# Will this change to a Trainium2 kernel pass its check?

The kernel runs 4 model parts in a row (eva02, gmlpl, whispd, pythia410) on the 8 cores of one Trainium2 chip. It is written with Tile and Bass and kept as a source tree under src/, which a build step joins into one file. The check builds it, runs it in the instruction-level simulator with the race detector on, and compares the outputs with a reference. The source before the change passes.

## The change

~~~diff
--- a/src/common/own.py
+++ b/src/common/own.py
@@ -1,8 +1,9 @@
 from src.common.section import wait
+from src.common.warm import warm
 def pick(k, n, b, a=16):
     wide, at = k.picks[a]
     return wide[:, at - a * b:at - a * b + a * n]
-def sum_rows(env, s, k, ps, land, rows, n, a, bias=None, residual=None, free=None, extra=None):
+def sum_rows(env, s, k, ps, land, rows, n, a, bias=None, residual=None, free=None, warmers=0):
     nc = env.nc
     halves, width = ps.shape[1], ps.shape[2]
     if not isinstance(residual, list):
@@ -12,6 +13,7 @@
     for h in range(halves):
         for i, (lhs, rhs) in enumerate(seeds):
             nc.tensor.matmul(ps[:, h, :], lhsT=lhs, rhs=rhs[:, h * width:(h + 1) * width], start=i == 0, stop=False)
+    warm(env, s, k, warmers)
     ticks = []
     for h in range(halves):
         for b in range(n):
--- a/src/eva02/ffn.py
+++ b/src/eva02/ffn.py
@@ -2,7 +2,7 @@
 from concourse.mybir import ActivationFunctionType as Act
 from src.common import shared_stats
 from src.common.section import wait
-from src.common.warm import prime
+from src.common.warm import prime, warm
 from src.eva02 import config as c
 class Gate:
     def __init__(self, env, s, p, k, w, pair_of, free=None):
@@ -62,7 +62,7 @@
     wait(env.nc.vector, mv_ready)
     for i in range(w.n):
         t = s.dve(env.nc.vector.tensor_scalar(out=w.hid[:, i, :], in0=w.hid[:, i, :], scalar1=w.mv[:, i, 0:1], scalar2=w.mv[:, i, 1:2], op0=Alu.subtract, op1=Alu.mult))
-    s.keep(t, w.mv)
+    s.keep(t, w.mv, w.hid)
     return t
 def norm_hidden(env, s, p, k, w, mv_ready, banks, free=None):
     nc, a = env.nc, env.arena
@@ -81,6 +81,7 @@
             wait(nc.vector, t)
             ready.append(s.dve(nc.vector.tensor_scalar(out=w.hidt[:, j, :], in0=ps, scalar1=p.cols2("g_hid", j), scalar2=p.cols2("b_hid", j), op0=Alu.mult, op1=Alu.add)))
     s.keep(t, w.hid)
+    warm(env, s, k, 2)
     s.keep(ready, w.hidt, *a.homes(banks))
     return ready
 def down_slot(env, s, p, w, i, pair, ready, free=None):
--- a/src/eva02/own.py
+++ b/src/eva02/own.py
@@ -26,11 +26,21 @@
 def low(env, s, w):
     t = s.pool(env.nc.gpsimd.tensor_tensor(out=w.xo[:], in0=w.x1[:], in1=high(w.x1), op=Alu.subtract))
     s.keep(t, w.x1, w.xo)
-def sum_ffn(env, s, p, k, w, pair):
+def sum_ffn(env, s, p, k, w, pair, whole):
     ps, eye = env.arena.pair(pair, 512, w.own), k.ident[:w.own, :w.own]
-    ticks = sum_rows(env, s, k, ps, w.land, w.own, w.n, 16, bias=p.brow[1][:], residual=[(eye, high(w.x1)), (eye, w.xo)])
-    s.keep(ticks[-1], w.land, p.brow[1], w.x1, w.xo, k.picks[16][0], k.ones, k.ident)
+    residual = [(eye, high(w.x1)), (eye, w.xo)] if whole else []
+    ticks = sum_rows(env, s, k, ps, w.land, w.own, w.n, 16, bias=p.brow[1][:], residual=residual, warmers=3 * whole)
+    s.keep(ticks[-1], w.land, p.brow[1], k.picks[16][0], k.ones)
+    if whole:
+        s.keep(ticks[-1], w.x1, w.xo, k.ident)
     return ps, ticks
+def add_residual(env, s, w, ps, ticks, pair):
+    for h in range(2):
+        cols = slice(h * 512, (h + 1) * 512)
+        wait(env.nc.vector, ticks[h])
+        t = s.dve(env.nc.vector.tensor_tensor(out=w.out[:, cols], in0=ps[:, h, :], in1=w.x1[:, cols], op=Alu.add))
+    s.keep(t, w.out, w.x1, env.arena.pairs[pair])
+    return t
 def copy_out(env, s, w, ps, ready, pair):
     for h in range(2):
         wait(env.nc.scalar, ready[h])
--- a/src/eva02/steps.py
+++ b/src/eva02/steps.py
@@ -118,25 +118,30 @@
         if 0 in slots:
             ps_done, mv = shared_stats.collect(env, s, k, w.st_all, w.mv, w.n, 6, c.EPS)
             s.keep(ps_done, pairs[3])
-            warm(env, s, k, 5)
+            warm(env, s, k, 8)
             ready = ffn.norm_hidden(env, s, p, k, w, mv, (4, 5, 6), ps_done)
             s.keep(s.now("act"), p.cols2.cols)
         used = {}
         for i in slots:
             used[i] = ffn.down_slot(env, s, p, w, i, i % 2, ready, used.get(i - 2))
-def norm_hidden(env, k, p, wave):
+def collect_hidden(env, k, p, wave):
     w = p.w[wave]
     with Section(env, f"eva_norm_{wave}") as s:
         done, mv = shared_stats.collect(env, s, k, w.st_all, w.mv, w.n, 6, c.EPS)
         s.keep(done, env.arena.pairs[3])
-        s.keep(ffn.normalize(env, s, w, mv), w.hid)
+        s.keep(mv, w.mv)
 def finish(env, k, p, wave, pair, norm, idle=0):
     w = p.w[wave]
     with Section(env, f"eva_out_{wave}") as s:
         warm(env, s, k, idle)
-        ps, ticks = own.sum_ffn(env, s, p, k, w, pair)
-        copied = own.copy_out(env, s, w, ps, norm.stats(s, ps, ticks, pair), pair)
-        norm.apply(s, w.out, copied)
+        whole = wave == "a"
+        ps, ticks = own.sum_ffn(env, s, p, k, w, pair, whole)
+        if whole:
+            done = own.copy_out(env, s, w, ps, norm.stats(s, ps, ticks, env.arena.pairs[pair]), pair)
+        else:
+            done = own.add_residual(env, s, w, ps, ticks, pair)
+            norm.stats(s, w.out[:].rearrange("p (h n) -> p h n", h=2), [done, None], w.out)
+        norm.apply(s, w.out, done)
 def store(env, w):
     for i in w.slots:
         t = c.ORDER[i]
--- a/src/gmlpl/enter.py
+++ b/src/gmlpl/enter.py
@@ -3,10 +3,10 @@
 class OwnNorm:
     def __init__(self, env, w):
         self.env, self.w = env, w
-    def stats(self, s, sums, ticks, pair):
+    def stats(self, s, sums, ticks, home):
         sums = [(sums[:c.OWN, 0, :], ticks[0]), (sums[:c.OWN, 1, :c.D - 512], ticks[1])]
         self.ready = row_stats(self.env, s, self.w.ln, sums, c.EPS)
-        s.keep(self.w.ln.read, self.env.arena.pairs[pair])
+        s.keep(self.w.ln.read, home)
         return self.w.ln.read
     def apply(self, s, x, ready):
         done = row_apply(self.env, s, self.w.ln, self.w.xn[:], x[:c.OWN, :c.D], [self.ready, ready])
--- a/src/gmlpl/steps.py
+++ b/src/gmlpl/steps.py
@@ -35,12 +35,14 @@
         done, mv = shared_stats.collect(env, s, k, w.st_all, w.mv, w.n, 6, c.EPS)
         s.keep(done, env.arena.pairs[3])
         spatial.norm_gate(env, s, p, w, mv)
-def mix(env, k, p, n):
+def mix(env, k, p, between):
     w, pairs = p.w["a"], env.arena.pairs
     with Section(env, "gmlp_mix_a") as s:
         ps_done, mv = shared_stats.collect(env, s, k, w.st_all, w.mv, w.n, 6, c.EPS)
         s.keep(ps_done, pairs[3])
-        env.fill.put(s, n, (7, 3))
+        between(s)
+        env.fill.put(s, 3, (7, 3, 2))
+        warm(env, s, k, 3)
         normed = spatial.norm_gate(env, s, p, w, mv)
         mixed = spatial.mix(env, s, p, k, w, (4, 5, 6), normed, ps_done)
         s.keep(mixed, pairs[2], pairs[3], w.u)
--- a/src/pythia410/cache.py
+++ b/src/pythia410/cache.py
@@ -2,7 +2,7 @@
 from src.common.section import wait
 from src.pythia410 import config as c
 CHUNKS = range(c.B // c.CHUNK)
-def turn_keys(env, s, p, k, chunks, banks, free=None):
+def turn_keys(env, s, p, k, chunks, banks, on_act, free=None):
     nc = env.nc
     done = []
     for n, i in enumerate(chunks):
@@ -14,7 +14,7 @@
         t = s.pe(tr)
         s.keep(t, kc, k.ident)
         dst = p.kt[:, i * c.CHUNK:(i + 1) * c.CHUNK, 0:c.PAST]
-        if n % 2:
+        if n in on_act:
             wait(nc.scalar, t)
             done.append(s.act(nc.scalar.copy(dst, ps)))
         else:
--- a/src/pythia410/load.py
+++ b/src/pythia410/load.py
@@ -12,10 +12,10 @@
     small = p.cols.loads() + [(p.cs, p.cs[:, i, :], env.ins["pythia410_" + n][0].partition_broadcast(c.B)) for i, n in enumerate(("cos", "sin"))]
     small += [(p.bqkv, p.bqkv[:, i, :], s("pythia410_b_" + n).unsqueeze(0)) for i, n in enumerate(("q", "k", "v"))]
     stream.load(small, [(p.wqkv, p.wqkv[:, :, i, :], by_k(env, n)) for i, n in enumerate(("q", "k", "v"))], [(p.wo, p.wo[:], s("pythia410_w_o"))], after=after)
-def ffn_weights(env, p, stream, after=None):
-    s = env.src
-    down = by_k(env, "down")
-    stream.load([(p.wup, p.wup[:], by_k(env, "up"))], *[[(p.wdown[h], p.wdown[h][:], down[:, :, h * 512:(h + 1) * 512])] for h in range(2)], after=after)
+def up(env, p, stream, after=None):
+    stream.load([(p.wup, p.wup[:], by_k(env, "up"))], after=after)
+def down(env, p, stream, h, after=None):
+    stream.load([(p.wdown[h], p.wdown[h][:], by_k(env, "down")[:, :, h * 512:(h + 1) * 512])], after=after)
 def bias_rows(env, p, stream):
     stream.load([(p.brow[i], p.brow[i][:], env.src("pythia410_b_" + n).unsqueeze(0)) for i, n in enumerate(("o", "down"))])
 
--- a/src/pythia410/plan.py
+++ b/src/pythia410/plan.py
@@ -14,8 +14,11 @@
         self.qd = zone.take("p_qd", [128, c.B, 2 * c.B])
         a["front"].rewind()
         self.vc = [a["front"].take(f"p_vc{i}", [128, n, c.COLS]) for i, n in enumerate(c.SPLIT)]
-        self.brow = [a["front"].take(f"p_brow{i}", [1, c.D]) for i in range(2)]
+        self.wdown = [None, a["front"].take("p_wdown1", [128, c.FK, c.D // 2])]
         assert a["front"].at <= env.gmlp_weights
+        a["front"].rewind(env.gmlp_positions[0])
+        self.wdown[0] = a["front"].take("p_wdown0", [128, c.FK, c.D // 2])
+        assert a["front"].at <= env.gmlp_positions[1]
         zone = a["side"]
         zone.rewind()
         t = zone.take
@@ -29,11 +32,9 @@
         vec = [(n, s("pythia410_" + n), 128) for n in ("g_a", "b_a", "g_m", "b_m", "b_up")]
         self.cols = Columns(env, zone, "p", 6, vec)
         assert zone.at <= env.whisp_kept
-        self.wdown = []
-        for i, (home, (start, end)) in enumerate(((a["front"], env.gmlp_positions), (zone, env.whisp_source))):
-            home.rewind(start)
-            self.wdown.append(home.take(f"p_wdown{i}", [128, c.FK, c.D // 2]))
-            assert home.at <= end
+        zone.rewind(env.whisp_source[0])
+        self.brow = [t(f"p_brow{i}", [1, c.D]) for i in range(2)]
+        assert zone.at <= env.whisp_source[1]
         zone.rewind(env.whisp_outputs)
         self.wup = t("p_wup", [128, c.KT, c.FF])
         self.hid = t("p_hid", [128, c.FK, c.B])
--- a/src/pythia410/steps.py
+++ b/src/pythia410/steps.py
@@ -2,9 +2,9 @@
 from src.common.section import Section
 from src.common.warm import prime, warm
 from src.pythia410 import attention, cache, output, project
-def turn_keys(env, k, p, chunks, banks=(4, 6)):
+def turn_keys(env, k, p, chunks, banks=(4, 6), on_act=(1,)):
     with Section(env, f"pythia_keys_{chunks[0]}") as s:
-        cache.turn_keys(env, s, p, k, chunks, banks)
+        cache.turn_keys(env, s, p, k, chunks, banks, on_act)
 def tokens(env, k, p, y, idle=0):
     with Section(env, "pythia_in") as s:
         warm(env, s, k, idle)
--- a/src/schedule.py
+++ b/src/schedule.py
@@ -9,7 +9,7 @@
 from src.eva02 import load as eload
 from src.eva02 import steps as eva
 from src.eva02.attention import Pipeline
-from src.eva02.ffn import LastSlot
+from src.eva02.ffn import LastSlot, normalize
 from src.eva02.pieces import Pieces as EvaPieces
 from src.eva02.plan import Plan as EvaPlan
 from src.gmlpl import config as gc
@@ -69,8 +69,7 @@
         eva.own_norm(env, k, e, "b", 2)
         m.gather(eb.xn[:], SPREAD, a=16)
     with meet(env, "a", ea.land[:]) as m:
-        eva.low(env, e, "b")
-        eva.down(env, k, e, "a")
+        eva.down(env, k, e, "a", idle=4)
         m.scatter(ea.part[:], a=16)
     wload.output_weights(env, w, stream, "co", after=ea.hidt)
     eva.gate(env, k, e, "b", [0])
@@ -90,40 +89,41 @@
         m.gather(ga.st_rows[:], STATS)
     wenter.residual_rows(env, w)
     eva.store(env, ea)
+    pload.values(env, q, stream, 0)
+    pload.down(env, q, stream, 0)
     gmlp.project_main(env, k, g, "a")
-    eva.norm_hidden(env, k, e, "b")
+    eva.collect_hidden(env, k, e, "b")
     EvaPieces(env, e, k, eb).down(env.fill)
-    with meet(env, "a", w.land[:, 0, :], ga.land[:], w.xb[:], eb.land[:], w.mg[:], gb.rows[:]) as m:
-        gmlp.mix(env, k, g, 5)
+    with meet(env, "a", w.land[:, 0, :], ga.land[:], w.xb[:], eb.land[:], env.y1[0:2], w.mg[:], gb.rows[:]) as m:
+        gmlp.mix(env, k, g, lambda s: normalize(env, s, eb, None))
         m.scatter(g.part3[:], whisp.TO_OWNERS, a=wc.OWN)
         gmlp.partials(env, k, g)
         m.scatter(ga.part[:], a=16)
-        eva.pieces(env, 1)
-        whisp.enter_rows(env, k, w, g.bout, 0)
+        whisp.enter_rows(env, k, w, g.bout, 1)
         m.gather(w.y1[:], whisp.TO_ALL)
-        eva.pieces(env, len(env.fill.left))
+        eva.pieces(env, len(env.fill.left), (7, 5))
         m.scatter(eb.part[:], a=16)
         gmlp.finish(env, k, g, "a", ea.out, 1)
-        pload.values(env, q, stream, 0, after=w.xb)
-        pload.keys(env, q, stream, pcache.CHUNKS)
+        m.gather(ga.out[:], TO_DRAM, a=16)
+        pload.keys(env, q, stream, pcache.CHUNKS, after=w.xb)
+        pload.values(env, q, stream, 1)
+        pload.down(env, q, stream, 1)
         whisp.self_attend(env, k, w)
         m.gather(w.mix[:], STATS)
         eva.finish(env, k, e, "b", 2, OwnNorm(env, gb))
         m.gather(gb.xn[:], SPREAD, a=16)
     enter = Enter(env, g, k, gb)
-    with meet(env, "a", env.y1[0:2], w.pays[:]) as m:
-        m.gather(ga.out[:], TO_DRAM, a=16)
+    with meet(env, "a", w.pays[:]) as m:
         whisp.cross_attend(env, k, w)
         m.scatter(w.pay[:], "R (S a) n -> S a R n", a=wc.OWN)
+    pload.attention_weights(env, q, stream, after=w.mixt)
+    pload.up(env, q, stream)
     gmlp.store(env, ga)
-    pload.attention_weights(env, q, stream, after=w.mixt)
-    pload.ffn_weights(env, q, stream)
+    pload.bias_rows(env, q, stream)
     with meet(env, "a", w.xn[:], gb.st_all[:]) as m:
         whisp.join(env, k, w, enter)
         m.gather(w.xn2[:], whisp.TO_ALL)
         m.gather(gb.st_rows[:], STATS)
-    pload.values(env, q, stream, 1)
-    pload.bias_rows(env, q, stream)
     pythia.turn_keys(env, k, q, pcache.CHUNKS[:3])
     eva.columns(env, k, q.cols)
     pcache.clear(env, q)
@@ -131,10 +131,10 @@
         whisp.feed_forward(env, k, w)
         m.scatter(w.pd[:], whisp.TO_OWNERS, a=wc.OWN)
         gmlp.norm_gate(env, k, g, "b")
+        pythia.turn_keys(env, k, q, pcache.CHUNKS[3:], (4, 5), (0, 1, 2))
         whisp.finish(env, k, w)
         m.gather(w.y2own[:], whisp.TO_ALL)
     pcache.tables(env, q)
-    pythia.turn_keys(env, k, q, pcache.CHUNKS[3:])
     GmlpPieces(env, g, k, gb).output(env.fill)
     eva.pieces(env, 3)
     with meet(env, "a", env.y0[2:5], gb.land[:], q.land[:, 0, :], env.y1[2:4], q.y[:]) as m:
--- a/src/whispd/cross_attention.py
+++ b/src/whispd/cross_attention.py
@@ -8,41 +8,41 @@
     nc, a = env.nc, env.arena
     stats = p.pay[:, c.COLS // 2:]
     out = a.bank(6, c.COLS, c.T).rearrange("p (h e) -> p h e", h=c.HEADS)
-    scored, expd, turned, copied = [], [], [], []
-    def scores(h):
+    scored, expd, turned, copied, valued = [], [], [], [], []
+    wait(nc.tensor, queries)
+    for h in range(c.HEADS):
         g, r = c.head_rows(h)
-        ps = a.pair(h % 2, 384, c.T)
-        wait(nc.tensor, queries, expd[h - 2] if h > 1 else None)
         for i in range(2):
-            mm = nc.tensor.matmul(ps[:, i, :], lhsT=p.q[g][r:r + 64, :], rhs=p.ckt[g][r:r + 64, i * 384:(i + 1) * 384], start=True, stop=True)
+            mm = nc.tensor.matmul(a.pair(h, 384, c.T)[:, i, :], lhsT=p.q[g][r:r + 64, :], rhs=p.ckt[g][r:r + 64, i * 384:(i + 1) * 384], start=True, stop=True)
         scored.append(s.pe(mm))
+    env.fill.put(s, 1, hold=True)
+    for h in range(c.HEADS):
+        ps = a.pair(h, 384, c.T)
         wait(nc.vector, scored[h])
         top = s.dve(nc.vector.tensor_reduce(out=stats[:, h:h + 1], in_=ps, axis=AX.XY, op=Alu.max, negate=True))
-        wait(nc.scalar, top, turned[h - 2] if h > 1 else None)
-        expd.append(s.act(nc.scalar.activation(out=p.cp[h % 2][:].rearrange("p (i n) -> p i n", i=2), in_=ps, func=Act.Exp, bias=stats[:, h:h + 1], accum_out=stats[:, 3 + h:4 + h])))
+        wait(nc.scalar, top)
+        expd.append(s.act(nc.scalar.activation(out=p.cp[h][:].rearrange("p (i n) -> p i n", i=2), in_=ps, func=Act.Exp, bias=stats[:, h:h + 1], accum_out=stats[:, 3 + h:4 + h])))
+    env.fill.settle(s)
     def turn(h):
-        pt = a.bank16(4 + h % 2, c.ST * c.T).rearrange("p (s t) -> p s t", s=c.ST)
-        wait(nc.tensor, expd[h], copied[h - 2] if h > 1 else None)
+        pt = a.bank16(2 * h, c.ST * c.T).rearrange("p (s t) -> p s t", s=c.ST)
+        wait(nc.tensor, expd[h])
         for i in range(c.ST):
-            tr = nc.tensor.transpose(pt[:, i, :], p.cp[h % 2][:, i * 128:(i + 1) * 128], k.ident[:c.T, :c.T])
+            tr = nc.tensor.transpose(pt[:, i, :], p.cp[h][:, i * 128:(i + 1) * 128], k.ident[:c.T, :c.T])
         turned.append(s.pe(tr))
         wait(nc.vector, turned[h], valued[h - 2] if h > 1 else None)
         copied.append(s.dve(nc.vector.tensor_copy(p.cpt[h % 2][:], pt)))
-    valued = []
     def values(h):
         wait(nc.tensor, copied[h])
         for i in range(c.ST):
             mm = nc.tensor.matmul(out[:, h, :], lhsT=p.cpt[h % 2][:, i, :], rhs=p.cv[:, i, h * 64:(h + 1) * 64], start=i == 0, stop=i == c.ST - 1)
         valued.append(s.pe(mm))
-    scores(0), scores(1)
-    env.fill.put(s, 1)
-    turn(0), scores(2), values(0), turn(1), values(1), turn(2), values(2)
+    turn(0), turn(1), values(0), turn(2), values(1), values(2)
     wait(nc.vector, expd)
     r = s.dve(nc.vector.reciprocal(p.sum[:], stats[:, 3:6]))
     wait(nc.vector, r, valued[-1])
     done = s.dve(nc.vector.tensor_tensor(out=p.pay[:, :c.COLS // 2].bitcast(BF16).rearrange("p (h e) -> p h e", h=c.HEADS), in0=out, in1=p.sum[:].unsqueeze(2).to_broadcast([c.T, c.HEADS, 64]), op=Alu.mult))
     s.keep(valued[-1], *p.q, *p.ckt, p.cv, *p.cp, *p.cpt, k.ident)
-    s.keep(done, p.pay, p.sum, *a.pairs)
+    s.keep(done, p.pay, p.sum, *a.pairs[:4])
     return done
 def join(env, s, p, beside):
     nc = env.nc
--- a/src/whispd/plan.py
+++ b/src/whispd/plan.py
@@ -78,9 +78,9 @@
         zone.rewind(start)
         self.mg = t("w_mg", [c.HALF, 8, c.COLS])
         zone.rewind(start)
-        self.cp = [t(f"w_cp{h}", [c.T, c.SRC]) for h in range(2)]
+        self.cp = [t(f"w_cp{h}", [c.T, c.SRC]) for h in range(3)]
+        self.cpt = [t(f"w_cpt{h}", [128, c.ST, c.T]) for h in range(2)]
         zone.rewind(start)
         self.cmix = t("w_cmix", [c.OWN, 2, c.D])
-        self.cpt = [t(f"w_cpt{h}", [128, c.ST, c.T]) for h in range(2)]
         zone.rewind(start)
 
--- a/src/whispd/steps.py
+++ b/src/whispd/steps.py
@@ -14,22 +14,20 @@
         enter.own_rows(env, s, p, k, bias, pair)
 def self_attend(env, k, p, idle=0):
     with Section(env, "whisp_self") as s:
-        warm(env, s, k, idle)
-        warm(env, s, k, 6)
+        warm(env, s, k, 10)
         t = row_norm(env, s, [p.ln[0]], [(p.xb[:], p.xn[:], None)], c.EPS)
         s.keep(t, p.xb)
         ready = turn(env, s, p, k, p.xn, p.ht, (4, 6), "g_a", "b_a", t)
+        warm(env, s, k, 3)
         s.keep(ready, p.xn)
         prime(env, s, k, Act.Exp)
         got = self_attention.project(env, s, p, k, ready)
         self_attention.attend(env, s, p, k, *got)
-def cross_attend(env, k, p, idle=0):
+def cross_attend(env, k, p):
     a = env.arena
     with Section(env, "whisp_cross") as s:
-        warm(env, s, k, idle)
         ps = a.pair(0, 384, c.T)
         seed(env, k, ps, c.T, p.brow[0], [(k.ident[:c.T, :c.T], p.xb)])
-        warm(env, s, k, 4)
         u = self_attention.turn_mix(env, s, p, k, 5)
         ticks = back(env, s, ps, p.mixt, p.wo, u)
         s.keep(ticks[-1], p.mixt, p.wo, p.brow[0], p.xb, k.ones)
@@ -41,7 +39,7 @@
         prime(env, s, k, Act.Exp)
         qs = heads_t(env, s, p, p.q, p.wcq, p.ht, (2, 3), "b_cq", 0.125, ready=ready)
         s.keep(s.now("pe"), p.wcq, p.ht)
-        cross_attention.attend(env, s, p, k, [qs, low])
+        cross_attention.attend(env, s, p, k, [qs, low, ready])
 def join(env, k, p, other):
     a = env.arena
     with Section(env, "whisp_join") as s:
@@ -52,7 +50,7 @@
         seed(env, k, ps, c.OWN, p.brow[1], [(mine, p.hi), (mine, p.lo)])
         def beside():
             prime(env, s, k, Act.Gelu_apprx_tanh)
-            env.fill.put(s, len(env.fill.left), (7, 6))
+            env.fill.put(s, 2, (7, 6))
         t = cross_attention.join(env, s, p, beside)
         u = cross_attention.turn_mix(env, s, p, k, 4, t)
         st = other.stats(s)
@@ -60,6 +58,7 @@
         s.keep(ticks[-1], p.cmixt, p.wco, p.brow[1], p.hi, p.lo, k.own[c.OWN], k.ones)
         t = norm_sum(env, s, p.ln[2], ps, ticks, p.oh, p.xn2)
         other.out(s, 5, st)
+        env.fill.put(s, len(env.fill.left), (7, 6))
         low = low_part(env, s, ps, p.oh, p.ol)
         s.keep(t, p.xn2)
         s.keep(low, a.pairs[0])
@@ -70,7 +69,7 @@
         s.keep(s.now("pe"), p.xn)
         prime(env, s, k, Act.Gelu_apprx_tanh)
         hid = ffn.up(env, s, p, (0, 1, 2), ready)
-        warm(env, s, k, 2)
+        warm(env, s, k, 1)
         ffn.down_partial(env, s, p, 2, hid, ready)
         s.keep(hid, env.arena.pairs[0], env.arena.pairs[1])
 def finish(env, k, p, idle=0):
~~~

## Review

The change splits norm_hidden into collect_hidden and a normalize inside mix. In the section file, what does keep do to a tile, and what do wait, now, pe, act and dve return?

~~~text
$ cat -n src/common/section.py | sed -n '1,80p'
1	from collections import namedtuple
2	Tick = namedtuple("Tick", "line n")
3	class Line:
4	    def __init__(self, tc, name, step=1):
5	        self.sem, self.step, self.n = tc.alloc_semaphore(name), step, 0
6	    def mark(self, inst):
7	        inst.then_inc(self.sem, self.step)
8	        self.n += self.step
9	        return Tick(self, self.n)
10	    @property
11	    def now(self):
12	        return Tick(self, self.n)
13	def flat(ticks):
14	    for t in ticks:
15	        if isinstance(t, (list, tuple)) and not isinstance(t, Tick):
16	            yield from flat(t)
17	        elif t is not None:
18	            yield t
19	def wait(engine, *ticks):
20	    top = {}
21	    for t in flat(ticks):
22	        if t.n > top.get(t.line, 0):
23	            top[t.line] = t.n
24	    for line, n in top.items():
25	        engine.wait_ge(line.sem, n)
26	class Section:
27	    def __init__(self, env, name):
28	        self.env, self.name, self.done = env, name, {}
29	        self.lines, self.kept, self.used, self.primed = env.lines, {}, {}, None
30	    def __enter__(self):
31	        for line in self.lines.values():
32	            line.n = 0
33	        self.guard = self.env.tc.tile_critical(name=self.name, done=self.done)
34	        self.guard.__enter__()
35	        return self
36	    def __exit__(self, *error):
37	        if error[0] is None:
38	            self.env.fill.settle(self)
39	            for (_, line), (tensor, n) in self.kept.items():
40	                self.done.setdefault((line.sem, n), []).append(tensor[:])
41	            for line in self.lines.values():
42	                if line.n:
43	                    self.done.setdefault((line.sem, line.n), [])
44	        return self.guard.__exit__(*error)
45	    def pe(self, inst):
46	        return self.lines["pe"].mark(inst)
47	    def act(self, inst):
48	        return self.lines["act"].mark(inst)
49	    def dve(self, inst):
50	        return self.lines["dve"].mark(inst)
51	    def pool(self, inst):
52	        return self.lines["pool"].mark(inst)
53	    def now(self, name):
54	        return self.lines[name].now
55	    def keep(self, ticks, *tensors):
56	        for tick in flat([ticks]):
57	            for tensor in tensors:
58	                key = tensor.name, tick.line
59	                if tick.n > self.kept.get(key, (None, 0))[1]:
60	                    self.kept[key] = tensor, tick.n
~~~

Section.keep records a tensor with a tick in kept, and __exit__ enters it into done. In src, where are Fill, put, settle and the warm function defined, and does put take a hold argument?

~~~text
$ grep -rnE 'class Fill|def put|def settle|def warm|hold=|fill\.put|def prime|class meet|def meet|warm\(' src
src/gmlpl/steps.py:18:        warm(env, s, k, idle)
src/gmlpl/steps.py:43:        env.fill.put(s, n, (7, 3))
src/common/warm.py:3:def warm(env, s, k, n):
src/common/warm.py:13:def prime(env, s, k, func):
src/common/warm.py:17:class Fill:
src/common/warm.py:22:    def put(self, s, n=1, banks=(BANK,), hold=False):
src/common/warm.py:35:    def settle(self, s, bank=None):
src/common/exchange.py:18:def meet(env, stream, *dsts):
src/whispd/self_attention.py:32:    warm(env, s, k, 3)
src/whispd/steps.py:13:        warm(env, s, k, idle)
src/whispd/steps.py:17:        warm(env, s, k, idle)
src/whispd/steps.py:18:        warm(env, s, k, 6)
src/whispd/steps.py:29:        warm(env, s, k, idle)
src/whispd/steps.py:32:        warm(env, s, k, 4)
src/whispd/steps.py:37:        env.fill.put(s, 1) or warm(env, s, k, 6)
src/whispd/steps.py:49:        env.fill.put(s, 1)
src/whispd/steps.py:55:            env.fill.put(s, len(env.fill.left), (7, 6))
src/whispd/steps.py:68:        warm(env, s, k, idle)
src/whispd/steps.py:73:        warm(env, s, k, 2)
src/whispd/steps.py:79:        warm(env, s, k, idle)
src/whispd/cross_attention.py:38:    env.fill.put(s, 1)
src/pythia410/steps.py:10:        warm(env, s, k, idle)
src/pythia410/steps.py:12:        env.fill.put(s, 2) or warm(env, s, k, 8)
src/pythia410/steps.py:15:        env.fill.put(s, 1) or warm(env, s, k, 2)
src/pythia410/steps.py:29:        warm(env, s, k, idle)
src/pythia410/attention.py:14:    env.fill.put(s, 1) or warm(env, s, k, 3)
src/eva02/steps.py:12:        warm(env, s, k, 12)
src/eva02/steps.py:56:            env.fill.put(s, n, banks)
src/eva02/steps.py:64:        warm(env, s, k, idle)
src/eva02/steps.py:96:        warm(env, s, k, idle)
src/eva02/steps.py:116:        warm(env, s, k, idle)
src/eva02/steps.py:121:            warm(env, s, k, 5)
src/eva02/steps.py:136:        warm(env, s, k, idle)
src/eva02/own.py:14:    warm(env, s, k, 6 if w.name == "a" else 0)
src/eva02/attention.py:94:                warm(self.env, self.s, self.k, 8)
src/eva02/attention.py:100:            self.env.fill.put(self.s) or warm(self.env, self.s, self.k, self.warmers)
~~~

Warm and Fill lie in src/common/warm.py, where put takes hold at line 22. Which banks do warm, prime, put and settle write, on which engines, and what do they keep?

~~~text
$ cat -n src/common/warm.py | sed -n '1,60p'
1	from src.common.section import wait
2	BANK = 7
3	def warm(env, s, k, n):
4	    if not n:
5	        return None
6	    from_ident = k.ident[:].unsqueeze(1).to_broadcast([128, 4, 128])
7	    wait(env.nc.tensor, s.used.get(BANK))
8	    for _ in range(n):
9	        mm = env.nc.tensor.matmul(env.arena.bank(BANK), lhsT=k.ident[:], rhs=from_ident, start=True, stop=True)
10	    t = s.pe(mm)
11	    s.keep(t, k.ident, *env.arena.homes([BANK]))
12	    return t
13	def prime(env, s, k, func):
14	    wait(env.nc.scalar, s.primed)
15	    s.primed = s.act(env.nc.scalar.activation(out=k.prime[:], in_=k.ones[:, :1], func=func))
16	    s.keep(s.primed, k.prime, k.ones)
17	class Fill:
18	    def __init__(self, env):
19	        self.env, self.left, self.held = env, [], []
20	    def add(self, work, needs=False):
21	        self.left.append((work, needs))
22	    def put(self, s, n=1, banks=(BANK,), hold=False):
23	        found = bool(self.left)
24	        for i in range(min(n, len(self.left))):
25	            bank = banks[i % len(banks)]
26	            work, needs = self.left.pop(0)
27	            self.settle(s, None if needs else bank)
28	            wait(self.env.nc.tensor, *(s.used.values() if needs else [s.used.get(bank)]))
29	            body = work(s, bank)
30	            next(body)
31	            self.held.append((bank, body))
32	            if not hold:
33	                self.settle(s, bank)
34	        return found
35	    def settle(self, s, bank=None):
36	        for held in [h for h in self.held if bank in (None, h[0])]:
37	            self.held.remove(held)
38	            try:
39	                next(held[1])
40	            except StopIteration as stop:
41	                s.used[held[0]] = stop.value
42	                s.keep(stop.value, *self.env.arena.homes([held[0]]))
~~~

Normalize of eva wave b now runs in the mix section ahead of the fill pieces. Do the pieces in src/eva02/pieces.py wait for its tick, and which tiles and banks do they read?

~~~text
$ cat -n src/eva02/pieces.py | sed -n '1,70p'
1	from concourse.mybir import ActivationFunctionType as Act
2	from src.common.section import wait
3	from src.eva02 import config as c
4	class Pieces:
5	    def __init__(self, env, p, k, w):
6	        self.env, self.nc, self.p, self.k, self.w = env, env.nc, p, k, w
7	    def down(self, fill):
8	        for j in range(c.FFK):
9	            fill.add(lambda s, bank, j=j: self.turn_hidden(s, bank, j))
10	        for i in range(self.w.n):
11	            for h in range(2):
12	                fill.add(lambda s, bank, i=i, h=h: self.down_half(s, bank, i, h), needs=i + h == 0)
13	    def turn_hidden(self, s, bank, j):
14	        nc, p, w = self.nc, self.p, self.w
15	        ps = self.env.arena.bank16(bank, w.n * 128, c.FFW)
16	        for i in range(w.n):
17	            tr = nc.tensor.transpose(ps[:, i * 128:(i + 1) * 128], w.hid[:, i, j * c.FFW:(j + 1) * c.FFW], self.k.ident[:])
18	        t = s.pe(tr)
19	        yield
20	        wait(nc.scalar, t)
21	        u = s.act(nc.scalar.activation(out=w.hidt[:, j, :], in_=ps, func=Act.Identity, scale=p.cols2("g_hid", j), bias=p.cols2("b_hid", j)))
22	        s.keep(t, w.hid, self.k.ident)
23	        s.keep(u, w.hidt, p.cols2.cols)
24	        return u
25	    def down_half(self, s, bank, i, h):
26	        nc, p, w, cols = self.nc, self.p, self.w, slice(h * 512, (h + 1) * 512)
27	        ps = self.env.arena.bank(bank)
28	        for j in range(c.FFK):
29	            mm = nc.tensor.matmul(ps, lhsT=w.hidt[:, j, i * 128:(i + 1) * 128], rhs=p.wdown[:, j, cols], start=j == 0, stop=j == c.FFK - 1)
30	        t = s.pe(mm)
31	        yield
32	        wait(nc.scalar, t)
33	        u = s.act(nc.scalar.copy(w.part[:, i, cols], ps))
34	        s.keep(t, w.hidt, p.wdown)
35	        s.keep(u, w.part)
36	        return u
~~~

The turn_hidden piece transposes w.hid on nc.tensor at line 17 with no wait on any tick of normalize, and put waits on s.used alone. What does gmlp.mix in src/gmlpl/steps.py run before the pieces, and could a tensor wait there cover normalize?

~~~text
$ cat -n src/gmlpl/steps.py | sed -n '1,70p'
1	from concourse.mybir import ActivationFunctionType as Act
2	from src.common import shared_stats
3	from src.common.rows import turn_slots
4	from src.common.section import Section
5	from src.common.warm import prime, warm
6	from src.gmlpl import config as c
7	from src.gmlpl import output, project, spatial
8	def ahead(env, k, p):
9	    pairs = env.arena.pairs
10	    with Section(env, "gmlp_ahead") as s:
11	        t = p.cols.turn(env, k.ident, s)
12	        s.keep(t, pairs[3], p.cols.cols)
13	        done = spatial.turn_positions(env, s, p, k, (4, 5))
14	        s.keep(done[-2:], pairs[2])
15	def project_in(env, k, p, wave, idle=0, main=True):
16	    w, pairs = p.w[wave], env.arena.pairs
17	    with Section(env, f"gmlp_in_{wave}") as s:
18	        warm(env, s, k, idle)
19	        v = project.GateHalf(env, s, p, k, w)
20	        ready = turn_slots(env, s, k, w.rows, w.ht, (4, 5, 6), p.cols, "g_a", "b_a", (1, 3, 5), v.block)
21	        s.keep(ready, p.cols.cols)
22	        s.keep(ready[-3:], pairs[2], pairs[3])
23	        prime(env, s, k, Act.Gelu_apprx_tanh)
24	        st = v.activate()
25	        t = shared_stats.turn_out(env, s, k, w.vst, w.st_rows, 6, st, ready)
26	        s.keep(t, pairs[3])
27	        if main:
28	            s.keep(project.main_half(env, s, p, w, (2, 3, 4), ready), pairs[1], pairs[2])
29	def project_main(env, k, p, wave):
30	    with Section(env, f"gmlp_main_{wave}") as s:
31	        s.keep(project.main_half(env, s, p, p.w[wave], (2, 3, 4)), *env.arena.pairs[1:3])
32	def norm_gate(env, k, p, wave):
33	    w = p.w[wave]
34	    with Section(env, f"gmlp_norm_{wave}") as s:
35	        done, mv = shared_stats.collect(env, s, k, w.st_all, w.mv, w.n, 6, c.EPS)
36	        s.keep(done, env.arena.pairs[3])
37	        spatial.norm_gate(env, s, p, w, mv)
38	def mix(env, k, p, n):
39	    w, pairs = p.w["a"], env.arena.pairs
40	    with Section(env, "gmlp_mix_a") as s:
41	        ps_done, mv = shared_stats.collect(env, s, k, w.st_all, w.mv, w.n, 6, c.EPS)
42	        s.keep(ps_done, pairs[3])
43	        env.fill.put(s, n, (7, 3))
44	        normed = spatial.norm_gate(env, s, p, w, mv)
45	        mixed = spatial.mix(env, s, p, k, w, (4, 5, 6), normed, ps_done)
46	        s.keep(mixed, pairs[2], pairs[3], w.u)
47	        t = output.partial(env, s, p, w, slice(1, 192, 2), 96, 0, p.part3, mixed)
48	        s.keep(t, p.part3)
49	def partials(env, k, p):
50	    w = p.w["a"]
51	    with Section(env, "gmlp_partials_a") as s:
52	        for i in range(w.n):
53	            t = output.partial(env, s, p, w, slice(i * 128, (i + 1) * 128), 128, (2, 0)[i], w.part[:, i, :], [None] * c.CK)
54	            s.keep(t, w.part)
55	def finish(env, k, p, wave, x, pair):
56	    with Section(env, f"gmlp_out_{wave}") as s:
57	        output.own_rows(env, s, p, k, p.w[wave], x[:c.OWN, :c.D], pair)
58	        s.keep(s.now("pe"), x)
59	def store(env, w):
60	    rows = slice(w.tokens.start, w.tokens.stop)
61	    env.nc.sync.dma_start(out=env.outs[1][rows, :].rearrange("(i p) d -> i p d", p=128), in_=env.y1[w.tiles[0]:w.tiles[-1] + 1])
~~~

Only collect stands before normalize and the pieces in mix. In src/eva02/ffn.py, on which engine does normalize write w.hid, and how did the other user, norm_hidden, guard its transposes?

~~~text
$ cat -n src/eva02/ffn.py | sed -n '54,104p'
54	            self.gate.block(kt)
55	        prime(self.env, s, self.k, Act.Silu)
56	        s.keep([self.gate.done[self.i], self.gate.silu(self.i)], self.env.arena.pairs[self.pair])
57	    def finish(self, s):
58	        self.gate.s = s
59	        st = self.gate.multiply(self.i, None)
60	        s.keep(shared_stats.turn_out(self.env, s, self.k, self.w.hst, self.w.st_rows, 6, st), self.env.arena.pairs[3])
61	def normalize(env, s, w, mv_ready):
62	    wait(env.nc.vector, mv_ready)
63	    for i in range(w.n):
64	        t = s.dve(env.nc.vector.tensor_scalar(out=w.hid[:, i, :], in0=w.hid[:, i, :], scalar1=w.mv[:, i, 0:1], scalar2=w.mv[:, i, 1:2], op0=Alu.subtract, op1=Alu.mult))
65	    s.keep(t, w.mv)
66	    return t
67	def norm_hidden(env, s, p, k, w, mv_ready, banks, free=None):
68	    nc, a = env.nc, env.arena
69	    t = normalize(env, s, w, mv_ready)
70	    wait(nc.tensor, t, free)
71	    ready = []
72	    for j in range(c.FFK):
73	        ps = a.bank16(banks[j], w.n * 128, c.FFW)
74	        for i in range(w.n):
75	            tr = nc.tensor.transpose(ps[:, i * 128:(i + 1) * 128], w.hid[:, i, j * c.FFW:(j + 1) * c.FFW], k.ident[:])
76	        t = s.pe(tr)
77	        if j == 1:
78	            wait(nc.scalar, t)
79	            ready.append(s.act(nc.scalar.activation(out=w.hidt[:, j, :], in_=ps, func=Act.Identity, scale=p.cols2("g_hid", j), bias=p.cols2("b_hid", j))))
80	        else:
81	            wait(nc.vector, t)
82	            ready.append(s.dve(nc.vector.tensor_scalar(out=w.hidt[:, j, :], in0=ps, scalar1=p.cols2("g_hid", j), scalar2=p.cols2("b_hid", j), op0=Alu.mult, op1=Alu.add)))
83	    s.keep(t, w.hid)
84	    s.keep(ready, w.hidt, *a.homes(banks))
85	    return ready
86	def down_slot(env, s, p, w, i, pair, ready, free=None):
87	    nc, a = env.nc, env.arena
88	    ps = a.pair(pair)
89	    wait(nc.tensor, free, ready)
90	    for h in range(2):
91	        for j in range(c.FFK):
92	            mm = nc.tensor.matmul(ps[:, h, :], lhsT=w.hidt[:, j, i * 128:(i + 1) * 128], rhs=p.wdown[:, j, h * 512:(h + 1) * 512], start=j == 0, stop=j == c.FFK - 1)
93	        t = s.pe(mm)
94	        if h:
95	            wait(nc.scalar, t)
96	            y = s.act(nc.scalar.copy(w.part[:, i, 512:1024], ps[:, 1, :]))
97	        else:
98	            wait(nc.vector, t)
99	            x = s.dve(nc.vector.tensor_copy(w.part[:, i, 0:512], ps[:, 0, :]))
100	    s.keep([x, y], a.pairs[pair], w.part)
101	    s.keep(t, w.hidt, p.wdown)
102	    return [x, y]
~~~

Normalize writes w.hid on nc.vector, and norm_hidden waits for t on nc.tensor at line 70 of ffn.py. What does collect issue on nc.tensor and nc.vector, and does a tensor wait follow normalize?

~~~text
$ cat -n src/common/shared_stats.py | sed -n '1,50p'
1	from src.common.norm import STATS, power
2	from src.common.section import wait
3	def turn_out(env, s, k, st, rows, bank, ready, free=None):
4	    nc = env.nc
5	    n = st.shape[1] * STATS
6	    ps = env.arena.bank(bank, 128, n)
7	    wait(nc.tensor, ready, free)
8	    turned = s.pe(nc.tensor.transpose(ps, st[:].rearrange("p n s -> p (n s)"), k.ident32[:]))
9	    s.keep(turned, st, k.ident32)
10	    wait(nc.vector, turned)
11	    t = s.dve(nc.vector.tensor_copy(rows[:], ps))
12	    s.keep(t, rows)
13	    return t
14	def collect(env, s, k, everyone, mv, n, bank, eps, free=None):
15	    nc = env.nc
16	    cols = n * STATS
17	    ps = env.arena.bank(bank, 8 * cols).rearrange("p (r s) -> p r s", r=8)
18	    wait(nc.tensor, free)
19	    for r in range(8):
20	        tr = nc.tensor.transpose(ps[:, r, :], everyone[:, r, :], k.ident32[:cols, :cols])
21	    t = s.pe(tr)
22	    s.keep(t, everyone, k.ident32)
23	    wait(nc.vector, t)
24	    for i in range(n):
25	        t = s.dve(nc.vector.bn_aggr(out=mv[:, i, :], in_=ps[:, :, i * STATS:(i + 1) * STATS]))
26	    done = power(env, s, mv[:, :, 1], eps, k.power[:].to_broadcast([128, n]), t)
27	    s.keep(done, k.power)
28	    return t, done
~~~

collect issues transposes on nc.tensor, then nc.vector steps, with no tensor wait after normalize. The build must get as far as the simulator for a race to appear. Which sizes do the configs give: D, B, SPLIT, FF, FFW, FFK, FK, CHUNK, COLS, PAST and SRC?

~~~text
$ grep -rnE '^(B|D|FF|FFW|FFK|FK|KT|KEYS|PAST|SPLIT|COLS|CHUNK|SRC|T|ST|OWN|HEADS|HALF|CH|CK|TILES|TOKENS|PAY|WAVES|SLOTS|LAYOUT)\b.*=|^[A-Z]+, [A-Z, ]+ =' src
src/gmlpl/config.py:2:D = 768
src/gmlpl/config.py:3:KT = D // 128
src/gmlpl/config.py:4:CH = 384
src/gmlpl/config.py:5:CK = CH // 128
src/gmlpl/config.py:7:TILES = 4
src/gmlpl/config.py:8:TOKENS = 128 * TILES
src/gmlpl/config.py:10:WAVES = {"a": (0, 1), "b": (2, 3)}
src/gmlpl/config.py:11:OWN = 32
src/whispd/config.py:3:D = 768
src/whispd/config.py:4:KT = D // 128
src/whispd/config.py:5:T = 96
src/whispd/config.py:6:HALF = 48
src/whispd/config.py:7:OWN = 12
src/whispd/config.py:8:HEADS = 3
src/whispd/config.py:10:COLS = HEADS * HD
src/whispd/config.py:12:SRC = 768
src/whispd/config.py:13:ST = SRC // 128
src/whispd/config.py:14:FF = 384
src/whispd/config.py:15:FK = FF // 128
src/whispd/config.py:16:PAY = COLS // 2 + 6
src/pythia410/config.py:2:D = 1024
src/pythia410/config.py:3:KT = D // 128
src/pythia410/config.py:4:B = 48
src/pythia410/config.py:5:OWN = 6
src/pythia410/config.py:7:COLS = 128
src/pythia410/config.py:8:PAST = 128
src/pythia410/config.py:9:KEYS = PAST + 1
src/pythia410/config.py:10:FF = 512
src/pythia410/config.py:11:FK = FF // 128
src/pythia410/config.py:14:CHUNK = 8
src/pythia410/config.py:15:SPLIT = (40, 8)
src/build.py:13:SRC = Path(__file__).resolve().parent
src/eva02/config.py:2:SLOTS = len(ORDER)
src/eva02/config.py:3:TOKENS = 128 * SLOTS
src/eva02/config.py:4:D = 1024
src/eva02/config.py:5:KT = D // 128
src/eva02/config.py:6:HEADS = 2
src/eva02/config.py:8:COLS = HEADS * HD
src/eva02/config.py:9:FF = 336
src/eva02/config.py:10:FFK, FFW = 3, 112
(43 lines in all)
~~~

The configs give FFK 3, so three pieces are turn_hidden. A wait between normalize and a transpose could also come from Tile if a critical body were ordered inside. What do the docs say about tile_critical bodies and their manual semaphores?

~~~text
$ grep -rnE tile_critical docs
(library or docs, not printed)
~~~

docs/trainium-docs/programming-models/02-tile.md line 118 says that Tile puts no waits of its own between one instruction of the body and another. Which entry and done rules do the lines after it give?

~~~text
$ cat -n docs/trainium-docs/programming-models/02-tile.md | sed -n '116,162p'
(library or docs, not printed)
~~~

By line 118 Tile does not order normalize before the transposes inside mix, and no wait read so far does. The first three pieces in mix are turn_hidden of eva wave b if nothing else is queued ahead. Where in src are fill pieces added, and where is Enter built?

~~~text
$ grep -rnE 'fill\.add|\.add\(lambda|Source\(|Enter\(|class Enter|class LastSlot|fill\.left' src
src/gmlpl/pieces.py:6:class Enter:
src/gmlpl/pieces.py:10:            env.fill.add(lambda s, bank, kt=kt: self.turn(s, bank, kt))
src/gmlpl/pieces.py:12:            env.fill.add(lambda s, bank, i=i: self.gate(s, bank, i), needs=i == 0)
src/gmlpl/pieces.py:14:            env.fill.add(lambda s, bank, m=m: self.main(s, bank, m))
src/gmlpl/pieces.py:68:            fill.add(lambda s, bank, m=m: self.mix(s, bank, m))
src/gmlpl/pieces.py:71:                fill.add(lambda s, bank, i=i, h=h: self.partial(s, bank, i, h), needs=i + h == 0)
src/schedule.py:45:    Source(env, w, k, env.fill)
src/schedule.py:68:        eva.pieces(env, len(env.fill.left))
src/schedule.py:104:        eva.pieces(env, len(env.fill.left))
src/schedule.py:113:    enter = Enter(env, g, k, gb)
src/schedule.py:143:        eva.pieces(env, len(env.fill.left))
src/whispd/source.py:8:            fill.add(lambda s, bank, kt=kt: self.turn(s, bank, kt))
src/whispd/source.py:11:                fill.add(lambda s, bank, g=g, h=h: self.keys(s, bank, g, h), needs=g + h == 0)
src/whispd/source.py:13:            fill.add(lambda s, bank, i=i: self.values(s, bank, i))
src/whispd/steps.py:55:            env.fill.put(s, len(env.fill.left), (7, 6))
src/eva02/attention.py:64:        if u % 3 == 0 or self.env.fill.left:
src/eva02/pieces.py:9:            fill.add(lambda s, bank, j=j: self.turn_hidden(s, bank, j))
src/eva02/pieces.py:12:                fill.add(lambda s, bank, i=i, h=h: self.down_half(s, bank, i, h), needs=i + h == 0)
src/eva02/ffn.py:48:class LastSlot:
~~~

Enter is in src/gmlpl/pieces.py at line 6. In join the change lets two pieces go in beside, before other.stats, and the rest after other.out. Do its stats and out, called in join, need pieces that now come after them, so that the build stops?

~~~text
$ cat -n src/gmlpl/pieces.py | sed -n '1,62p'
1	from concourse.mybir import AluOpType as Alu
2	from concourse.mybir import ActivationFunctionType as Act
3	from src.common.section import wait
4	from src.common.shared_stats import turn_out
5	from src.gmlpl import config as c
6	class Enter:
7	    def __init__(self, env, p, k, w):
8	        self.env, self.nc, self.p, self.k, self.w, self.made = env, env.nc, p, k, w, []
9	        for kt in range(0, c.KT, 2):
10	            env.fill.add(lambda s, bank, kt=kt: self.turn(s, bank, kt))
11	        for i in range(w.n):
12	            env.fill.add(lambda s, bank, i=i: self.gate(s, bank, i), needs=i == 0)
13	        for m in range(c.CK):
14	            env.fill.add(lambda s, bank, m=m: self.main(s, bank, m))
15	    def turn(self, s, bank, kt):
16	        nc, p, w = self.nc, self.p, self.w
17	        ps = self.env.arena.bank16(bank, 4 * 128).rearrange("p (j n) -> p j n", j=2)
18	        for j in range(2):
19	            for b in range(2):
20	                tr = nc.tensor.transpose(ps[:, j, b * 128:(b + 1) * 128], w.rows[:, b, (kt + j) * 128:(kt + j + 1) * 128], self.k.ident[:])
21	        t = s.pe(tr)
22	        yield
23	        wait(nc.scalar, t)
24	        for j in range(2):
25	            u = s.act(nc.scalar.activation(out=w.ht[:, kt + j, :], in_=ps[:, j, :], func=Act.Identity, scale=p.cols("g_a", kt + j), bias=p.cols("b_a", kt + j)))
26	        s.keep(t, w.rows, self.k.ident)
27	        s.keep(u, w.ht, p.cols.cols)
28	        return u
29	    def gate(self, s, bank, i):
30	        nc, p, w = self.nc, self.p, self.w
31	        ps = self.env.arena.bank(bank, c.CH)
32	        nc.tensor.matmul(ps, lhsT=self.k.ones[:], rhs=p.bv[:], start=True, stop=False)
33	        for kt in range(c.KT):
34	            mm = nc.tensor.matmul(ps, lhsT=w.ht[:, kt, i * 128:(i + 1) * 128], rhs=p.win[:, kt, 1, :], start=False, stop=kt == c.KT - 1)
35	        t = s.pe(mm)
36	        yield
37	        wait(nc.scalar, t)
38	        u = s.act(nc.scalar.activation(out=p.v[w.tiles[i]][:], in_=ps, func=Act.Gelu_apprx_tanh))
39	        s.keep(t, w.ht, p.win, p.bv, self.k.ones)
40	        s.keep(u, p.v[w.tiles[i]])
41	        self.made.append(u)
42	        return u
43	    def main(self, s, bank, m):
44	        nc, p, w = self.nc, self.p, self.w
45	        ps = self.env.arena.bank(bank, w.n * 128)
46	        for kt in range(c.KT):
47	            mm = nc.tensor.matmul(ps, lhsT=p.win[:, kt, 0, m * 128:(m + 1) * 128], rhs=w.ht[:, kt, :], start=kt == 0, stop=kt == c.KT - 1)
48	        t = s.pe(mm)
49	        yield
50	        wait(nc.scalar, t)
51	        u = s.act(nc.scalar.activation(out=w.u[:, m, :], in_=ps, func=Act.Gelu_apprx_tanh, bias=p.cols("b_u", m)))
52	        s.keep(t, w.ht, p.win)
53	        s.keep(u, w.u, p.cols.cols)
54	        return u
55	    def stats(self, s):
56	        for i, tile in enumerate(self.w.tiles):
57	            wait(self.nc.vector, self.made[i])
58	            t = s.dve(self.nc.vector.bn_stats(out=self.w.vst[:, i, :], in_=self.p.v[tile][:]))
59	            s.keep(t, self.p.v[tile])
60	        return t
61	    def out(self, s, bank, ready):
62	        s.keep(turn_out(self.env, s, self.k, self.w.vst, self.w.st_rows, bank, ready), *self.env.arena.homes([bank]))
~~~

Enter queues three turns, two gates and three mains. Puts of one, one, one and two leave both gates done before stats, so that build risk is closed. The lines of mix, Pieces.turn_hidden, Fill.put and normalize leave one access unordered. Question for the run: does the check report a data race on e_hid_b in section gmlp_mix_a?

## Verdict

1. The change splits eva norm_hidden: collect_hidden computes mv in its own section, and normalize runs inside gmlp_mix_a as between(s), ahead of put(s, 3, (7, 3, 2)).
2. Before, normalize stood in section eva_norm_b with w.hid kept, so Tile made the transposes in gmlp_mix_a wait at the section edge.
3. Now normalize (ffn.py 61-66) rewrites w.hid in place on nc.vector, and its tick, returned by between(s), is dropped. Pieces.turn_hidden (pieces.py 13-18) transposes w.hid on nc.tensor without a wait on the tick of normalize. Fill.put (warm.py 28) waits on s.used, which is empty when the section starts. collect (shared_stats.py 14-28) issues its tensor work first. 02-tile.md line 118 says that Tile puts no waits of its own between the instructions of a body. DVE writes and PE reads are unordered: this should fire.
4. Enter gates precede stats. That build risk is closed.

Forecast: data race.

## The check

~~~text
tile_stack_eva02_gmlpl_whispd_pythia410.py: 50 modules, 2648 lines
E   concourse.bass_interp.WorkerRaceCondition: Worker process crashed during simulation: 1 (exit code 1), 3 (exit code 1), 4 (exit code 1), 5 (exit code 1), 7 (exit code 1), 8 (exit code 1)
E   Worker 1 raised bass_rust.RaceCondition: Single-core race (core 0)
E   WRITE(timed_kernel/e_hid_b_202) without proper synchronization with prior op READ(timed_kernel/e_hid_b_202) which is PE instruction #671, but this WRITE is only synchronized with PE instructions through #670.
E   Prior Instruction I-2100 :  PE Matmult out=[dt.bfloat16@banks4_set:[[1024, 112], [1, 128]]] in=[dt.bfloat16@timed_kernel/ident_96_set:[[128, 128], [1, 128]], dt.bfloat16@timed_kernel/e_hid_b_202_set:[[1008, 128], [1, 112]]] start_tensor_calc=True stop_tensor_calc=True is_transpose=True tile_size=(128, 128) tile_position=(0, 0)  layer=timed_kernel
E   Current Instruction I-2097 : DVE TensorScalarPtr wait:S[line_pe]>=122 out=[dt.bfloat16@timed_kernel/e_hid_b_202_set:[[1008, 128], [1, 336]]] in=[dt.bfloat16@timed_kernel/e_hid_b_202_set:[[1008, 128], [1, 336]], dt.float32@timed_kernel/e_mv_b_206_set:[[6, 128], [1, 1]], dt.float32@timed_kernel/e_mv_b_206_set+1:[[6, 128], [1, 1]]] op0=AluOpType.subtract reverse0=False op1=AluOpType.mult reverse1=False apply_transpose=False is_tensor_scalar_addr=False is_scalar_tensor_tensor=False is_tensor_tensor_scan=False negate_second_output=False  update:S[line_dve]++1 layer=timed_kernel
E   Prior READ AP: PhysicalAccessPattern(ap=[[1008, 128], [1, 112]], offset=0, dtype=dt.bfloat16, dynamic_ap_info=None, memref='timed_kernel/e_hid_b_202', memsetref='timed_kernel/e_hid_b_202_set', shape_register=None, bass_ap=None)
E   Current WRITE AP: PhysicalAccessPattern(ap=[[1008, 128], [1, 336]], offset=0, dtype=dt.bfloat16, dynamic_ap_info=None, memref='timed_kernel/e_hid_b_202', memsetref='timed_kernel/e_hid_b_202_set', shape_register=None, bass_ap=None)
E   Shadow view of prior READ:1111
E   Shadow view of current WRITE:938
E   Prior Instruction Traceback:
E     File "test_sim_stack_eva02_gmlpl_whispd_pythia410.py", line 1161, in test_tile_stack_eva02_gmlpl_whispd_pythia410
E       _rtest()
E     File "test_sim_stack_eva02_gmlpl_whispd_pythia410.py", line 867, in test_tile_stack_eva02_gmlpl_whispd_pythia410
E       _ret = tile_stack_eva02_gmlpl_whispd_pythia410_kernel(tc, ins, outs)
E     File "src/main.py:9, in tile_stack_eva02_gmlpl_whispd_pythia410_kernel
E       schedule__run(tc, ins, outs)
E     File "src/schedule.py:167, in schedule__run
E       schedule__program(env, k, stream, e, g, w, q)
E     File "src/schedule.py:98, in schedule__program
E       gmlpl_steps__mix(env, k, g, lambda s: eva02_ffn__normalize(env, s, eb, None))
E     File "src/gmlpl/steps.py:44, in gmlpl_steps__mix
E       env.fill.put(s, 3, (7, 3, 2))
E     File "src/common/warm.py:30, in put
E       next(body)
E     File "src/eva02/pieces.py:17, in turn_hidden
E       tr = nc.tensor.transpose(ps[:, i * 128:(i + 1) * 128], w.hid[:, i, j * eva02_config__FFW:(j + 1) * eva02_config__FFW], self.k.ident[:])
E   Current Instruction Traceback:
E     File "test_sim_stack_eva02_gmlpl_whispd_pythia410.py", line 1161, in test_tile_stack_eva02_gmlpl_whispd_pythia410
E       _rtest()
E     File "test_sim_stack_eva02_gmlpl_whispd_pythia410.py", line 867, in test_tile_stack_eva02_gmlpl_whispd_pythia410
E       _ret = tile_stack_eva02_gmlpl_whispd_pythia410_kernel(tc, ins, outs)
E     File "src/main.py:9, in tile_stack_eva02_gmlpl_whispd_pythia410_kernel
E       schedule__run(tc, ins, outs)
E     File "src/schedule.py:167, in schedule__run
E       schedule__program(env, k, stream, e, g, w, q)
E     File "src/schedule.py:98, in schedule__program
E       gmlpl_steps__mix(env, k, g, lambda s: eva02_ffn__normalize(env, s, eb, None))
E     File "src/gmlpl/steps.py:43, in gmlpl_steps__mix
E       between(s)
E     File "src/schedule.py:98, in <lambda>
...
E     File "src/eva02/ffn.py:64, in eva02_ffn__normalize
E       t = s.dve(env.nc.vector.tensor_scalar(out=w.hid[:, i, :], in0=w.hid[:, i, :], scalar1=w.mv[:, i, 0:1], scalar2=w.mv[:, i, 1:2], op0=eva02_ffn__Alu.subtract, op1=eva02_ffn__Alu.mult))
E   caused by RuntimeError: in instruction I-2097: OpDebugInfo(OpDebugInfoData { op_name: None, tensorizer_id: None, filename: Some("tile_stack_eva02_gmlpl_whispd_pythia410.py"), lineno: Some(606), bass_funcname: Some("eva02_ffn__normalize"), kernel_name: Some("test_tile_stack_eva02_gmlpl_whispd_pythia410:timed_kernel"), 
E   (The other workers' errors are in this exception's `raised`, and on stderr.)
1 failed
~~~

## Finding the cause

The run answered yes: the race detector names e_hid_b, DVE normalize at ffn.py line 64 against the PE transpose at pieces.py line 17, both inside gmlp_mix_a. Do the other workers in check.log raise on the same tensor, or does another error stand there?

~~~text
$ grep -rnE 'without proper synchronization|Worker [0-9]+ raised|Deadlock|deadlock|uninitialized|potentially conflicting' check.log
438:E   Worker 1 raised bass_rust.RaceCondition: Single-core race (core 0)
439:E   WRITE(timed_kernel/e_hid_b_202) without proper synchronization with prior op READ(timed_kernel/e_hid_b_202) which is PE instruction #671, but this WRITE is only synchronized with PE instructions through #670.
~~~

The grep leaves the question open for the other workers: it matched one message, that of worker 1, on e_hid_b_202 and PE instruction #671, and no deadlock or uninitialized text. The patch puts the missing tensor wait on the tick of normalize ahead of the pieces. Does the changed kernel then pass?

The message names a DVE write of e_hid_b (ffn.py line 64, normalize) that is not ordered with a PE transpose reading e_hid_b (pieces.py line 17). Both are issued in gmlp_mix_a: mix calls between(s) at gmlpl/steps.py line 43, which runs normalize and returns its tick, drops the tick, and at line 44 puts three turn_hidden pieces. Fill.put waits on s.used alone, which holds no tick of normalize, and collect leaves nc.tensor without any wait on that DVE step, so the transposes run ahead of normalize. Between the instructions of a critical body Tile puts no waits of its own. The change set it off by moving normalize out of the section eva_norm_b, whose edge ordered the write before the read.

~~~diff
--- a/src/gmlpl/steps.py
+++ b/src/gmlpl/steps.py
@@ -1,7 +1,7 @@
 from concourse.mybir import ActivationFunctionType as Act
 from src.common import shared_stats
 from src.common.rows import turn_slots
-from src.common.section import Section
+from src.common.section import Section, wait
 from src.common.warm import prime, warm
 from src.gmlpl import config as c
 from src.gmlpl import output, project, spatial
@@ -40,7 +40,7 @@
     with Section(env, "gmlp_mix_a") as s:
         ps_done, mv = shared_stats.collect(env, s, k, w.st_all, w.mv, w.n, 6, c.EPS)
         s.keep(ps_done, pairs[3])
-        between(s)
+        wait(env.nc.tensor, between(s))
         env.fill.put(s, 3, (7, 3, 2))
         warm(env, s, k, 3)
         normed = spatial.norm_gate(env, s, p, w, mv)
~~~

The race on e_hid_b is likely gone, because nc.tensor now waits for the last normalize step before the first transpose, and the vector queue reaches that step without needing the pieces. The kernel likely passes; the score banks of cross attention stay the unread risk.

~~~text
tile_stack_eva02_gmlpl_whispd_pythia410.py: 50 modules, 2648 lines
Relative error of output 0 in the simulator: 5.331e-03
Relative error of output 1 in the simulator: 6.434e-03
Relative error of output 2 in the simulator: 7.815e-03
Relative error of output 3 in the simulator: 8.286e-03
1 passed
~~~

The fix was run again with one part left out at a time (lines of the changed kernel):
- src/gmlpl/steps.py:4: needed; without it: E   NameError: name 'wait' is not defined
- src/gmlpl/steps.py:43: needed; without it: E   concourse.bass_interp.WorkerRaceCondition: Worker process crashed during simulation: 1 (exit code 1), 3 (exit code 1), 4 (exit code 1), 6 (exit code 1), 8 (exit code 1)

## Why

The change moved normalize for eva wave b out of section eva_norm_b into gmlp_mix_a, where mix in src/gmlpl/steps.py called between(s) at line 43 and dropped the returned tick. normalize rewrites e_hid_b on nc.vector (src/eva02/ffn.py line 64), and mix then puts turn_hidden pieces, which transpose e_hid_b on nc.tensor (src/eva02/pieces.py line 17). According to 02-tile.md, Tile puts no waits of its own between the instructions of a tile_critical body. The first run raised RaceCondition on e_hid_b between these two instructions. With nc.tensor waiting for that tick, the kernel passed; with line 43 of the fix left out, WorkerRaceCondition returned, though the printed line names no tensor.

In these versions, normalize's write and the transposes of e_hid_b held with a section edge or a tensor wait on its tick between them, and raced with neither.

Read before the verdict: src/common/section.py:1-80, src/common/warm.py:1-60, src/eva02/pieces.py:1-70, src/gmlpl/steps.py:1-70, src/eva02/ffn.py:54-104, src/common/shared_stats.py:1-50, docs/trainium-docs/programming-models/02-tile.md:116-162, src/gmlpl/pieces.py:1-62.
